# Will this change to a Trainium2 kernel pass its check?

The kernel runs 4 model parts in a row (aimv2, gmlpb, mamba370, rnnt) on the 8 cores of one Trainium2 chip. It is written with Tile and Bass and kept as a source tree under src/, which a build step joins into one file. The check builds it, runs it in the instruction-level simulator with the race detector on, and compares the outputs with a reference. The source before the change passes.

## The change

~~~diff
--- a/src/aimv2/attention.py
+++ b/src/aimv2/attention.py
@@ -69,7 +69,6 @@
         permute(k, range(4))
         k.dve.hold(nc.gpsimd, norm.freed[TILES - 1])
         own = own_rows(k, own_lane)
-        k.pool.hold(nc.gpsimd, k.pool(nc.gpsimd.memset(k["h0"][:], 0.0)))
         rows = vectors.load(k, vector_lane)
         attend.weights(0, 0, lambda j: scores.step(1, 1))
         for b in range(3):
--- a/src/common/consts.py
+++ b/src/common/consts.py
@@ -1,11 +1,10 @@
 from src.common.arena import CONST
-from src.common.dims import ALU, BF16, F32, SEQ, STEPS
+from src.common.dims import ALU, BF16, F32
 PLAN = {
     "ident": (CONST, [128, 128], BF16),
     "ones": (CONST + 256, [128, 128], BF16),
     "causal": (CONST + 512, [128, 128], BF16),
     "identf": (CONST + 768, [128, 128], F32),
-    "sel": (CONST + 1280, [128, STEPS, 32], BF16),
     "eps": (CONST + 2944, [128, 1], F32),
     "fold": (CONST + 2976, [128, 128], F32),
     "fold4": (CONST + 4672, [128, 128], F32),
@@ -43,9 +42,4 @@
     _diagonals(k, "fold4", 0.25, 32)
     _causal(k, "causal")
     _causal(k, "causalf")
-    t, g = k["sel"], k.nc.gpsimd
-    k.pool.hold(g, k.pool(g.memset(t[:], 0.0)))
-    for base in (0, -64):
-        k.pool.hold(g, k.pool(g.affine_select(out=t[:, :, 0:SEQ], in_=t[:, :, 0:SEQ], compare_op=ALU.not_equal, fill=1.0, base=base,
-                                              pattern=[[-SEQ, STEPS], [-1, SEQ]], channel_multiplier=1)))
 
--- a/src/common/vectors.py
+++ b/src/common/vectors.py
@@ -1,18 +1,18 @@
 import concourse.bass as bass
 from src.common.arena import CONST
-from src.common.dims import BF16, F32
+from src.common.dims import BF16, F32, SEQ
 from src.common.pe import flip, flip_out
-FIRST = {"gmlpb_g_a0": 0, "gmlpb_b_a0": 4, "mamba370_g_a": 8, "mamba370_g_o": 16, "taps": 32, "rnnt_g_m": 48, "rnnt_b_m": 52, "rnnt_b_mup": 56}
-ROWS = 72
+FIRST = {"gmlpb_g_a0": 0, "gmlpb_b_a0": 4, "mamba370_g_a": 8, "mamba370_g_o": 16, "taps": 32, "rnnt_g_m": 48, "rnnt_b_m": 52, "rnnt_b_mup": 56, "rnnt_b_in": 72}
+ROWS = 84
 PLAN = {
     "rows": (CONST + 3488, [ROWS, 128], BF16),
-    "cols": (CONST + 3744, [128, ROWS], F32),
+    "cols": (CONST + 1280, [128, ROWS], F32),
     "urows": (CONST + 4032, [16, 96], BF16),
     "ucols": (CONST + 4224, [96, 16], F32),
     "skip": (CONST + 4288, [128, 2], BF16),
     "hdt": (CONST + 4320, [128, 2, 4], BF16),
     "hf": (CONST + 4352, [128, 4], F32),
-    "h0": (CONST + 4384, [128, 128], BF16),
+    "h0": (CONST + 1664, [SEQ, 512], BF16),
     "ghalf": (CONST + 4640, [128, 4], F32),
 }
 def column(k, name, n):
@@ -34,8 +34,7 @@
         lane.dma(start(out=out, in_=ins["mamba370_skip"][h:h + 1].partition_broadcast(64), allow_slow_non_contiguous=True))
     for i, n in enumerate(("dt_bias", "a_log")):
         lane.dma(start(out=k["hdt"][:, i, :], in_=ins[f"mamba370_{n}"].partition_broadcast(128)))
-    for g in range(4):
-        lane.dma(start(out=k["h0"][32 * g:32 * g + 6, :], in_=ins["rnnt_h0"][:, 128 * g:128 * g + 128]))
+    lane.dma(start(out=k["h0"][:], in_=ins["rnnt_h0"]))
     return lane.n
 def turn(k, banks):
     view, c = flip(k, banks[0], k["rows"], ROWS, 1)
--- a/src/mamba370/sequence.py
+++ b/src/mamba370/sequence.py
@@ -65,7 +65,7 @@
         mix.join(3)
         mix.product(3, vd)
         end = mix.finish(1, nc.vector, k.dve)
-        finished(k, ["rrow", "bo", "bmd"], (k.io[0], rows))
+        finished(k, ["bo", "bmd"], (k.io[0], rows))
         finished(k, "send5_0", (k.pool, first))
         finished(k, "send5_1", (k.dve, end))
         first_out(k, 1, k.bank[7])
--- a/src/rnnt/drive.py
+++ b/src/rnnt/drive.py
@@ -1,30 +1,22 @@
-from src.common.dims import A
+from src.common.dims import A, ALU
 from src.common.pe import flip, flip_out, mm
+from src.common.vectors import column
+GATES = (("r", 0, 3), ("n", 2, 5), ("z", 1, 7))
 def drive(k, ready):
-    nc, pe, act, dve = k.nc, k.pe, k.act, k.dve
-    xT, out = k["rxT"], k["drive"]
+    nc, pe, dve, xT = k.nc, k.pe, k.dve, k["rxT"]
     dve.hold(nc.tensor, ready)
-    view, c = flip(k, k.bank[7], k["y2"][0:A, 0:512], A, 4)
+    view, c = flip(k, k.bank[2], k["y2"][0:A, 0:512], A, 4)
     dve.hold(nc.tensor, flip_out(k, xT[:], view, c))
     k.stream.ready(nc.tensor, "rin0", "rin1")
-    for bank, at in ((2, 0), (3, 1)):
-        gates = ((0, 0), (2, 64)) if at == 0 else ((1, 0),)
-        for kt in range(5):
-            for gate, row in gates:
-                ps = k.bank[bank][row:row + A, :]
-                if kt < 4:
-                    last = mm(k, ps, xT[:, kt, :], k[f"rin{kt // 2}"][:, kt % 2, gate, :], kt == 0)
-                else:
-                    last = mm(k, ps, k["ones"][0:1, 0:A], k["rrow"][:, 512 * gate:512 * gate + 512], False, True)
-        c = pe(last)
-        pe.hold(nc.scalar, c)
-        if at == 0:
-            act(nc.scalar.copy(out[0:A, 0, :], k.bank[2][0:A, :]))
-            pe.hold(nc.vector, c)
-            dve(nc.vector.tensor_copy(out[64:64 + A, 0, :], k.bank[2][64:64 + A, :]))
-        else:
-            act(nc.scalar.copy(out[0:A, 1, :], k.bank[3][0:A, :]))
+    bias, done = column(k, "rnnt_b_in", 12), {}
+    for name, gate, bank in GATES:
+        out = k.bank[bank][:, 0:4 * A].rearrange("p (t a) -> p t a", t=4)
+        for t in range(4):
+            for kt in range(4):
+                last = mm(k, out[:, t], k[f"rin{kt // 2}"][:, kt % 2, gate, 128 * t:128 * t + 128], xT[:, kt, :], kt == 0, kt == 3)
+        pe.hold(nc.vector, pe(last))
+        done[name] = dve(nc.vector.tensor_tensor(k[f"drive_{name}"][:], out, bias[:, 4 * gate:4 * gate + 4].unsqueeze(2).to_broadcast([128, 4, A]), ALU.add))
     for h in range(2):
-        k.stream.release(f"rin{h}", pe, c)
-    return [(dve, dve.n), (act, act.n)]
+        k.stream.release(f"rin{h}", pe, pe.n)
+    return done
 
--- a/src/rnnt/last.py
+++ b/src/rnnt/last.py
@@ -1,10 +1,10 @@
 from src.aimv2.down import rest_out
 from src.common.dims import LN_EXP, SIGMOID
-from src.common.pe import Feed, warm
+from src.common.pe import Feed
 from src.common.section import behind, finished, section
 from src.mamba370 import own
+from src.rnnt import loop
 from src.rnnt.drive import drive
-from src.rnnt.loop import loop
 from src.rnnt.mlp import mlp, residual, statistics
 def last(k):
     nc = k.nc
@@ -12,32 +12,32 @@
         nc.scalar.preload_act_table_set(LN_EXP)
         gained, squared = own.gains_out(k)
         k.dve.hold(nc.gpsimd, gained[1])
-        nc.gpsimd.memset(k["trC"][:], 0.0)
-        padded = k.pool(nc.gpsimd.memset(k["hT2"][:], 0.0))
+        padded = k.pool(nc.gpsimd.memset(k["trC"][:], 0.0))
+        state = loop.first(k, k.bank[5])
         first = Feed(own.w_out(k, 0, gained, lambda: k.act.hold(nc.vector, scale), k.bank[2]))
         first.take(8)
         scale = own.sums(k, squared[1], k.bank[1])
         nc.scalar.preload_act_table_set(SIGMOID)
         first.drain()
         ready = k.dve.n
-        ready = drive(k, ready)
+        loop.early(k, state)
+        driven = drive(k, ready)
         k.pool.hold(nc.vector, padded)
         k.stream.issue("rup0")
         k.stream.issue("rdn0")
         half = []
-        rest = Feed(own.w_out(k, 1, gained, lambda: None, k.bank[1]))
-        def between(i, place):
-            if i == 6 and place:
+        rest = Feed(own.w_out(k, 1, gained, lambda: None, k.bank[3]))
+        def between(i):
+            if i == 7:
                 half.append(residual(k, 0, k.dve.n))
-            elif rest.take() < 1:
+            elif not rest.take(2):
                 k.stream.issue("rdn1")
-                warm(k, k.bank[3], 1)
         def after(i):
-            if i == 7:
+            if i == 8:
                 statistics(k, 0, half[0])
-            if i == 0:
+            if i == 1:
                 rest_out(k, k.bank[0])
-        end = loop(k, ready, between, after)
+        end = loop.loop(k, driven, between, after)
         nc.scalar.preload_act_table_set(LN_EXP)
         end = mlp(k, end)
         finished(k, "y3", (k.dve, end))
--- a/src/rnnt/loads.py
+++ b/src/rnnt/loads.py
@@ -17,7 +17,6 @@
 DENSE += [(f"rdn{h}", [128, 8, 512], _plain("rnnt_w_mdown", 0, 512, 1024 * h, 1024 * h + 1024)) for h in range(2)]
 def biases(k, lane):
     start = k.nc.sync.dma_start
-    lane.dma(start(out=k["rrow"][:], in_=k.ins["rnnt_b_in"].unsqueeze(0)))
     for t, name in (("bo", "rnnt_b_o"), ("bmd", "rnnt_b_mdown")):
         for j in range(4):
             lane.dma(start(out=k[t][32 * j:32 * j + 32, :], in_=k.ins[name][128 * j:128 * j + 128].partition_broadcast(32)))
--- a/src/rnnt/loop.py
+++ b/src/rnnt/loop.py
@@ -1,77 +1,71 @@
-from src.common.dims import A, ACT, ALU, SEQ, STEPS
-from src.common.pe import mm
-R, N, Z, TURN = 4, 5, 2, 6
+from src.common.dims import ACT, ALU, SEQ, STEPS
+from src.common.pe import flip, mm
+R, N, Z = 4, 1, 6
 BACK = ((R, 1), (N, 0), (Z, 2))
-DRIVE = {R: (0, 0, 0), N: (64, 0, 128), Z: (0, 1, 0)}
-def turn(k, slot, *terms):
-    nc, pe, dve = k.nc, k.pe, k.dve
-    six = k["ident"][:].rearrange("p (g b) -> p g b", g=4)[:, :, 0:SEQ]
-    out = k.bank[TURN][:, 0:4 * SEQ].rearrange("p (g b) -> p g b", g=4)
-    for i, (term, ready) in enumerate(terms):
-        dve.hold(nc.tensor, ready)
-        last = mm(k, out, term, six, i == 0, i == len(terms) - 1)
-    pe.hold(nc.vector, pe(last))
-    c = dve(nc.vector.tensor_copy(k["hT2"][:, slot % 2, :, 0:SEQ], out))
-    if slot:
-        dve(nc.vector.tensor_copy(k["trC"][:, :, SEQ * (slot - 1):SEQ * slot], out))
-    return c
-def drive_part(k, i, bank, lane, c):
-    row, gate, lo = DRIVE[bank]
-    lane.hold(k.nc.tensor, c)
-    for g in range(4):
-        mm(k, k.bank[bank][32 * g:32 * g + 32, lo:lo + 128], k["sel"][row:row + A, i, :], k["drive"][row:row + A, gate, 128 * g:128 * g + 128], True)
-def loop(k, ready, between, after):
+def _sums(bank):
+    return bank[:, 0:4 * SEQ].rearrange("p (t b) -> p t b", t=4)
+def _slot(t, i):
+    return t[:, :, SEQ * i:SEQ * i + SEQ]
+def _back(k, bank, gate, state, fresh):
+    out = _sums(k.bank[bank])
+    for t in range(4):
+        for kt in range(4):
+            last = mm(k, out[:, t], k[f"rback{kt // 2}"][:, kt % 2, gate, 128 * t:128 * t + 128], state[:, kt, :], fresh and t == kt == 0, kt == 3)
+    return k.pe(last)
+def _drive(k, bank, name, i, start=True):
+    return mm(k, _sums(k.bank[bank]), k["ident"][:], _slot(k[f"drive_{name}"], i), start)
+def first(k, bank):
+    nc, dve = k.nc, k.dve
+    view, c = flip(k, bank, k["h0"][:], SEQ, 4)
+    k.pe.hold(nc.vector, c)
+    dve(nc.vector.tensor_copy(k["h0T"][:], view))
+    return dve(nc.vector.tensor_copy(k["state0"][:], view))
+def early(k, ready):
+    k.dve.hold(k.nc.tensor, ready)
+    k.stream.ready(k.nc.tensor, "rback0", "rback1")
+    return {bank: _back(k, bank, gate, k["h0T"], True) for bank, gate in BACK if bank != N}
+def loop(k, driven, between, after):
     nc, pe, act, dve = k.nc, k.pe, k.act, k.dve
-    state = [k["state0"], k["state1"]]
-    rg, zg, ng, rn, rn2, zh, omz, nt, zhb, ntb = (k[n] for n in ("rg", "zg", "ng", "rn", "rn2", "zh", "omz", "nt", "zhb", "ntb"))
-    first = dve(nc.vector.tensor_copy(state[0][:], k["h0"][:]))
-    flipped = turn(k, 0, (k["h0"][:], first))
-    for lane, c in ready:
-        lane.hold(nc.tensor, c)
-    k.stream.ready(nc.tensor, "rback0", "rback1")
-    for bank in (R, N, Z):
-        drive_part(k, 0, bank, dve, 0)
+    rg, zg, ng, rn, rn2, gap, part = (k[n] for n in ("rg", "zg", "ng", "rn", "rn2", "gap", "part"))
+    read, moved = {}, 0
     for i in range(STEPS):
-        old, new = state[i % 2], state[1 - i % 2]
-        dve.hold(nc.tensor, flipped)
+        old, new = k[f"state{i % 2}"], k[f"state{1 - i % 2}"]
+        state = _slot(k["trC"], i - 1) if i else k["h0T"]
         done = {}
         for bank, gate in BACK:
-            for kt in range(4):
-                for g in range(4):
-                    w = k[f"rback{kt // 2}"][:, kt % 2, gate, 128 * g:128 * g + 128]
-                    last = mm(k, k.bank[bank][32 * g:32 * g + 32, 0:128], k["hT2"][:, i % 2, kt, :], w, False, kt == 3)
-            done[bank] = pe(last)
+            name = {R: "r", Z: "z"}.get(bank)
+            if name and i:
+                act.hold(nc.tensor, read[bank])
+                _drive(k, bank, name, i)
+            dve.hold(nc.tensor, moved)
+            if name and not i:
+                dve.hold(nc.tensor, driven[name])
+                done[bank] = pe(_drive(k, bank, name, 0, False))
+            else:
+                done[bank] = _back(k, bank, gate, state, not name)
         pe.hold(nc.scalar, done[R])
-        r_read = act(nc.scalar.activation(rg[:], k.bank[R][:, 0:128], ACT.Sigmoid))
+        read[R] = act(nc.scalar.activation(rg[:], _sums(k.bank[R]), ACT.Sigmoid))
+        act.hold(nc.vector, read[R])
+        pe.hold(nc.vector, done[N])
+        dve(nc.vector.tensor_tensor(rn[:], rg[:], _sums(k.bank[N]), ALU.mult))
+        dve.hold(nc.vector)
+        c = dve(nc.vector.tensor_tensor(rn2[:], rn[:], _slot(k["drive_n"], i), ALU.add))
+        dve.hold(nc.scalar, c)
+        c = act(nc.scalar.activation(ng[:], rn2[:], ACT.Tanh))
         pe.hold(nc.scalar, done[Z])
-        z_ready = act(nc.scalar.activation(zg[:], k.bank[Z][:, 0:128], ACT.Sigmoid))
-        z_read = act(nc.scalar.activation(omz[:], k.bank[Z][:, 0:128], ACT.Sigmoid, scale=-1.0))
-        act.hold(nc.vector, r_read)
-        pe.hold(nc.vector, done[N])
-        dve(nc.vector.tensor_tensor(rn[:], rg[:], k.bank[N][:, 0:128], ALU.mult))
+        read[Z] = act(nc.scalar.activation(zg[:], _sums(k.bank[Z]), ACT.Sigmoid))
+        act.hold(nc.vector, c)
+        dve(nc.vector.tensor_tensor(gap[:], old[:], ng[:], ALU.subtract))
+        act.hold(nc.vector, read[Z])
         dve.hold(nc.vector)
-        n_read = dve(nc.vector.tensor_tensor(rn2[:], rn[:], k.bank[N][:, 128:256], ALU.add))
-        dve.hold(nc.scalar, n_read)
-        act(nc.scalar.activation(ng[:], rn2[:], ACT.Tanh))
-        act.hold(nc.vector, z_ready)
-        kept = dve(nc.vector.tensor_tensor(zhb[:], zg[:], old[:], ALU.mult))
-        dve(nc.vector.tensor_tensor(zh[:], zg[:], old[:], ALU.mult))
-        act.hold(nc.vector)
-        added = dve(nc.vector.tensor_tensor(ntb[:], ng[:], omz[:], ALU.mult))
-        dve(nc.vector.tensor_tensor(nt[:], ng[:], omz[:], ALU.mult))
+        dve(nc.vector.tensor_tensor(part[:], zg[:], gap[:], ALU.mult))
+        dve.hold(nc.vector)
+        moved = dve(nc.vector.tensor_tensor(_slot(k["trC"], i), ng[:], part[:], ALU.add))
         if i + 1 < STEPS:
-            drive_part(k, i + 1, R, act, r_read)
-        between(i, 0)
-        if i + 1 < STEPS:
-            drive_part(k, i + 1, N, dve, n_read)
-            drive_part(k, i + 1, Z, act, z_read)
-        between(i, 1)
-        flipped = turn(k, i + 1, (zhb[:], kept), (ntb[:], added))
-        if i + 1 < STEPS:
-            dve.hold(nc.vector, added + 1)
-            dve(nc.vector.tensor_tensor(new[:], nt[:], zh[:], ALU.add))
+            dve(nc.vector.tensor_tensor(new[:], ng[:], part[:], ALU.add))
+        between(i)
         after(i)
     for h in range(2):
         k.stream.release(f"rback{h}", pe, pe.n)
-    return dve.n
+    return moved
 
--- a/src/rnnt/plan.py
+++ b/src/rnnt/plan.py
@@ -1,17 +1,13 @@
 from src.common.arena import EXTRA
 from src.common.arena import WORK as W
-from src.common.dims import A, BF16, F32
-from src.rnnt.config import DIM, GATES
+from src.common.dims import A, BF16, F32, SEQ
 PLAN = {
-    "rrow": (EXTRA + 1024, [1, GATES], BF16),
     "rxT": (W + 41760, [128, 4, A], BF16),
-    "drive": (W + 42272, [128, 2, DIM], BF16),
-    "hT2": (W + 45344, [128, 2, 4, 32], BF16),
-    "zhb": (W + 45856, [128, 128], BF16),
-    "ntb": (W + 46112, [128, 128], BF16),
-    "state0": (W + 48160, [128, 128], F32),
-    "state1": (W + 48672, [128, 128], F32),
-    **{n: (W + 49440 + 512 * i, [128, 128], F32) for i, n in enumerate(("rg", "zg", "ng", "rn", "rn2", "zh", "omz", "nt"))},
+    "drive_r": (W + 42272, [128, 4, A], BF16),
+    "drive_z": (W + 42752, [128, 4, A], BF16),
+    "drive_n": (W + 43232, [128, 4, A], F32),
+    "h0T": (W + 44192, [128, 4, SEQ], BF16),
+    **{n: (W + 44256 + 96 * i, [128, 4, SEQ], F32) for i, n in enumerate(("state0", "state1", "rg", "zg", "ng", "rn", "rn2", "gap", "part"))},
     "trC": (W + 53536, [128, 4, 64], BF16),
     "bo": (EXTRA + 4096, [128, 128], BF16),
     "bmd": (EXTRA + 4352, [128, 128], BF16),
~~~

## Review

The diff moves the recurrent loop to a transposed layout and calls mm with start and stop flags, flip and Feed from src/common/pe.py. What do mm, flip, flip_out and Feed do with start, stop and the PSUM region, and what does mm take as defaults?

~~~text
$ cat -n src/common/pe.py | sed -n '1,70p'
1	from src.common.dims import ALU, BF16
2	def mm(k, out, lhsT, rhs, start, stop=False):
3	    return k.nc.tensor.matmul(out, lhsT, rhs, start=start, stop=stop, skip_group_check=True)
4	def flip(k, bank, src, n, tiles, width=128):
5	    step = 1024 // tiles
6	    ps = bank[:].bitcast(BF16).rearrange("p (t n) -> p t n", n=step)
7	    for t in range(tiles):
8	        last = k.nc.tensor.transpose(ps[0:width, t, 0:n], src[:, width * t:width * t + width], k["ident"][0:n, 0:n])
9	    return ps[0:width, :, 0:n], k.pe(last)
10	def flip_out(k, out, view, count, cols=None):
11	    k.pe.hold(k.nc.vector, count)
12	    if cols is None:
13	        return k.dve(k.nc.vector.tensor_copy(out, view))
14	    tiles = view.shape[1]
15	    for t in range(tiles):
16	        c = k.dve(k.nc.vector.tensor_scalar(out[:, t, :], view[:, t, :], cols[:, t:t + 1], cols[:, tiles + t:tiles + t + 1], ALU.mult, ALU.add))
17	    return c
18	class Feed:
19	    def __init__(self, *pieces):
20	        self.queue = list(pieces)
21	    def add(self, *pieces):
22	        self.queue += pieces
23	    def take(self, n=1):
24	        for i in range(n):
25	            while self.queue:
26	                try:
27	                    next(self.queue[0])
28	                    break
29	                except StopIteration:
30	                    self.queue.pop(0)
31	            else:
32	                return i
33	        return n
34	    def drain(self):
35	        while self.take():
36	            pass
37	def warm(k, bank, n, columns=512):
38	    for _ in range(n):
39	        last = k.nc.tensor.matmul(bank[:, 0:columns], k["ones"][:], k["ones"][:, 0:1].to_broadcast([128, columns]), start=True, stop=True)
40	    return k.pe(last)
~~~

Lines 2 to 9 of src/common/pe.py show that mm passes start straight through with stop false by default. The diff places h0 and cols at new CONST offsets and h0T, state0 and the drives at new WORK offsets. Which other tiles of src/ lie at those offsets?

~~~text
$ grep -rnE 'CONST \+ |\(CONST, |(W|WORK) \+ (3[5-9]|4[0-9])[0-9]{3}\b|^(CONST|WORK|EXTRA)|^(A|SEQ|STEPS)\b.*=|^from src.common.arena import WORK' src
src/aimv2/plan.py:3:from src.common.arena import WORK as W
src/aimv2/plan.py:16:    **{f"xn{i}": (W + 36864 + 2048 * i, [128, DIM], BF16) for i in range(XN)},
src/aimv2/plan.py:17:    **{f"xt{i}": (W + 45056 + 2048 * i, [128, DIM], BF16) for i in range(TILES)},
src/aimv2/plan.py:18:    **{f"pT{i}": (W + 38912 + 1024 * i, [128, 512], BF16) for i in range(PT)},
src/aimv2/plan.py:19:    "diag": (W + 47104, [128, 4, 128], BF16),
src/aimv2/plan.py:20:    "nmb0": (W + 48128, [128, 512], BF16),
src/aimv2/plan.py:21:    "nmb1": (W + 49152, [128, 512], BF16),
src/aimv2/plan.py:25:    "mx": (CONST + 5216, [128, 10, 4], F32),
src/aimv2/plan.py:26:    "nm": (CONST + 5376, [128, 10], F32),
src/aimv2/plan.py:27:    "rinv": (CONST + 5440, [128, 12], F32),
src/aimv2/plan.py:39:    "sg0": (W + 39808, [128, 3, OWN], BF16),
src/aimv2/plan.py:40:    "sg1": (W + 40768, [128, 3, OWN], BF16),
src/common/arena.py:5:CONST = 0
src/common/arena.py:7:WORK = 22 * KB
src/common/arena.py:11:EXTRA = RING + SLOT * SLOTS
src/common/dims.py:6:STEPS, SEQ = 10, 6
src/common/dims.py:7:A, B, C, D = 60, 4, 32, 64
src/common/consts.py:4:    "ident": (CONST, [128, 128], BF16),
src/common/consts.py:5:    "ones": (CONST + 256, [128, 128], BF16),
src/common/consts.py:6:    "causal": (CONST + 512, [128, 128], BF16),
src/common/consts.py:7:    "identf": (CONST + 768, [128, 128], F32),
src/common/consts.py:8:    "sel": (CONST + 1280, [128, STEPS, 32], BF16),
src/common/consts.py:9:    "eps": (CONST + 2944, [128, 1], F32),
src/common/consts.py:10:    "fold": (CONST + 2976, [128, 128], F32),
src/common/consts.py:11:    "fold4": (CONST + 4672, [128, 128], F32),
src/common/consts.py:12:    "scrap": (CONST + 5184, [128, 1], F32),
src/common/consts.py:13:    "causalf": (CONST + 5504, [128, 128], F32),
src/common/consts.py:14:    "onef": (CONST + 6016, [128, 1], F32),
src/common/consts.py:15:    "heads": (CONST + 6048, [12, 4], BF16),
src/common/vectors.py:8:    "rows": (CONST + 3488, [ROWS, 128], BF16),
src/common/vectors.py:9:    "cols": (CONST + 3744, [128, ROWS], F32),
src/common/vectors.py:10:    "urows": (CONST + 4032, [16, 96], BF16),
src/common/vectors.py:11:    "ucols": (CONST + 4224, [96, 16], F32),
src/common/vectors.py:12:    "skip": (CONST + 4288, [128, 2], BF16),
src/common/vectors.py:13:    "hdt": (CONST + 4320, [128, 2, 4], BF16),
src/common/vectors.py:14:    "hf": (CONST + 4352, [128, 4], F32),
src/common/vectors.py:15:    "h0": (CONST + 4384, [128, 128], BF16),
src/common/vectors.py:16:    "ghalf": (CONST + 4640, [128, 4], F32),
src/gmlpb/plan.py:2:from src.common.arena import WORK as W
src/gmlpb/plan.py:10:    "gs": (W + 41728, [ABC, HALF], BF16),
(55 lines in all)
~~~

The list stops at 40 of 55 lines; in it the CONST bytes from 1280 to 2944 hold sel alone, and the WORK tiles of mamba370 and rnnt are still unseen. Open hazards: order of the rback slots against rin, banks 3 to 7 still being read, the wait for h0, and bias columns. From the diff of vectors.py: how does it load rows and turn cols?

~~~text
$ cat -n src/common/vectors.py | sed -n '1,70p'
1	import concourse.bass as bass
2	from src.common.arena import CONST
3	from src.common.dims import BF16, F32
4	from src.common.pe import flip, flip_out
5	FIRST = {"gmlpb_g_a0": 0, "gmlpb_b_a0": 4, "mamba370_g_a": 8, "mamba370_g_o": 16, "taps": 32, "rnnt_g_m": 48, "rnnt_b_m": 52, "rnnt_b_mup": 56}
6	ROWS = 72
7	PLAN = {
8	    "rows": (CONST + 3488, [ROWS, 128], BF16),
9	    "cols": (CONST + 3744, [128, ROWS], F32),
10	    "urows": (CONST + 4032, [16, 96], BF16),
11	    "ucols": (CONST + 4224, [96, 16], F32),
12	    "skip": (CONST + 4288, [128, 2], BF16),
13	    "hdt": (CONST + 4320, [128, 2, 4], BF16),
14	    "hf": (CONST + 4352, [128, 4], F32),
15	    "h0": (CONST + 4384, [128, 128], BF16),
16	    "ghalf": (CONST + 4640, [128, 4], F32),
17	}
18	def column(k, name, n):
19	    return k["cols"][:, FIRST[name]:FIRST[name] + n]
20	def load(k, lane):
21	    nc, ins, rows = k.nc, k.ins, k["rows"]
22	    start, pid = nc.gpsimd.dma_start, nc.gpsimd.partition_id()
23	    for name, lo in FIRST.items():
24	        if name != "taps":
25	            src = ins[name].rearrange("(k p) -> k p", p=128)
26	            lane.dma(start(out=rows[lo:lo + src.shape[0], :], in_=src))
27	    taps, lo = ins["mamba370_taps"], FIRST["taps"]
28	    for f in range(2):
29	        lane.dma(start(out=rows[lo + 4 * f:lo + 4 * f + 4, :], in_=taps[:, bass.ds(pid * 256 + 128 * f, 128)]))
30	        lane.dma(start(out=rows[lo + 8 + 4 * f:lo + 12 + 4 * f, :], in_=taps[:, 2048 + 128 * f:2176 + 128 * f]))
31	    lane.dma(start(out=k["urows"][:], in_=ins["gmlpb_b_in0"][0:1536].rearrange("(u p) -> u p", p=96)))
32	    for h in range(4):
33	        out = k["skip"][64 * (h % 2):64 * (h % 2) + 64, h // 2:h // 2 + 1]
34	        lane.dma(start(out=out, in_=ins["mamba370_skip"][h:h + 1].partition_broadcast(64), allow_slow_non_contiguous=True))
35	    for i, n in enumerate(("dt_bias", "a_log")):
36	        lane.dma(start(out=k["hdt"][:, i, :], in_=ins[f"mamba370_{n}"].partition_broadcast(128)))
37	    for g in range(4):
38	        lane.dma(start(out=k["h0"][32 * g:32 * g + 6, :], in_=ins["rnnt_h0"][:, 128 * g:128 * g + 128]))
39	    return lane.n
40	def turn(k, banks):
41	    view, c = flip(k, banks[0], k["rows"], ROWS, 1)
42	    flip_out(k, k["cols"][:].unsqueeze(1), view, c)
43	    view, c = flip(k, banks[1], k["urows"], 16, 1, 96)
44	    flip_out(k, k["ucols"][:].unsqueeze(1), view, c)
~~~

The diff has the tensor engine call stream.ready for rback0 and rback1 before rin0 and rin1. Where are these slots issued, in what order, and which lines define ready, release and issue?

~~~text
$ grep -rnE 'rback|rin0|rin\{|"rin|stream\.issue|rup0|rdn0|rdn1|def (issue|ready|release)|SLOTS|vectors\.|rnnt_b_in' src
src/aimv2/plan.py:27:    "rinv": (CONST + 5440, [128, 12], F32),
src/aimv2/dense.py:19:        k.stream.issue("wpg")
src/aimv2/dense.py:29:                vectors.turn(k, k.bank[6:8])
src/aimv2/dense.py:31:                k.stream.issue(ISSUE[g])
src/aimv2/attention.py:28:        k.stream.issue("up4")
src/aimv2/attention.py:73:        rows = vectors.load(k, vector_lane)
src/aimv2/attention.py:89:        finished(k, list(vectors.PLAN), (vector_lane, rows))
src/aimv2/attend.py:42:            k.dve(nc.vector.reciprocal(k["rinv"][:, 4 * b + 2 * h:4 * b + 2 * h + 2], self.acc[h][:].rearrange("p (t f) -> p t f", t=2)[:, :, 128]))
src/aimv2/attend.py:47:            last = nc.scalar.activation(k["mixn"][:, t, :], out, ACT.Copy, scale=k["rinv"][:, 4 * b + t:4 * b + t + 1])
src/common/arena.py:10:SLOTS = 14
src/common/arena.py:11:EXTRA = RING + SLOT * SLOTS
src/common/stream.py:1:from src.common.arena import RING, SLOT, SLOTS
src/common/stream.py:7:        self.lane = [Lane(k.tc, f"slot{s}") for s in range(SLOTS)]
src/common/stream.py:25:    def issue(self, upto):
src/common/stream.py:34:    def ready(self, engine, *names):
src/common/stream.py:38:    def release(self, name, lane, count, last=True):
src/gmlpb/dense_out.py:19:        k.stream.issue("down12")
src/gmlpb/spatial.py:20:                    k.stream.issue("down10")
src/mamba370/sequence.py:18:        k.stream.issue("rback0")
src/mamba370/sequence.py:20:        k.stream.issue("mwo10")
src/mamba370/sequence.py:59:        k.stream.issue("mwo11")
src/rnnt/drive.py:9:    k.stream.ready(nc.tensor, "rin0", "rin1")
src/rnnt/drive.py:16:                    last = mm(k, ps, xT[:, kt, :], k[f"rin{kt // 2}"][:, kt % 2, gate, :], kt == 0)
src/rnnt/drive.py:28:        k.stream.release(f"rin{h}", pe, c)
src/rnnt/last.py:25:        k.stream.issue("rup0")
src/rnnt/last.py:26:        k.stream.issue("rdn0")
src/rnnt/last.py:33:                k.stream.issue("rdn1")
src/rnnt/loop.py:31:    k.stream.ready(nc.tensor, "rback0", "rback1")
src/rnnt/loop.py:41:                    w = k[f"rback{kt // 2}"][:, kt % 2, gate, 128 * g:128 * g + 128]
src/rnnt/loop.py:75:        k.stream.release(f"rback{h}", pe, pe.n)
src/rnnt/mlp.py:57:    k.stream.ready(nc.tensor, "rup0", "rup1", "rdn0", "rdn1")
src/rnnt/mlp.py:91:    for name in ("rwo", "rup0", "rup1", "rdn0", "rdn1"):
src/rnnt/loads.py:13:GATES = [(f"rin{h}", [128, 2, 3, 512], _gates("rnnt_w_in", h, [(0, 0, 3)])) for h in range(2)]
src/rnnt/loads.py:14:GATES += [(f"rback{h}", [128, 2, 3, 512], _gates("rnnt_w_back", h, [(0, 2, 1), (1, 0, 2)])) for h in range(2)]
src/rnnt/loads.py:20:    lane.dma(start(out=k["rrow"][:], in_=k.ins["rnnt_b_in"].unsqueeze(0)))
~~~

The diff of vectors.py places rnnt_b_in at rows 72 to 83 of rows, so at columns 72 to 83 of cols, and attention.py line 89 finishes those tiles on the vector lane. src/mamba370/sequence.py line 18 issues up to rback0, with mwo10 and mwo11 after it. From src/common/stream.py, named by the last grep: in what order are slots issued, and what does ready wait on?

~~~text
$ cat -n src/common/stream.py | sed -n '1,50p'
1	from src.common.arena import RING, SLOT, SLOTS
2	from src.common.lanes import Lane
3	from src.common.section import finished
4	class Stream:
5	    def __init__(self, k, loads, slots):
6	        self.k, self.loads, self.next = k, loads, 0
7	        self.lane = [Lane(k.tc, f"slot{s}") for s in range(SLOTS)]
8	        self.slot = {load[0]: s for load, s in zip(loads, slots, strict=True)}
9	        self.holder, self.freed = {}, set()
10	        self.credit, self.arrival = {}, {}
11	        k.lanes += self.lane
12	        k.loose |= set(self.lane)
13	    def restart(self):
14	        self.credit, self.arrival = {}, {}
15	    def take(self, engine):
16	        name, shape, _ = self.loads[self.next]
17	        s = self.slot[name]
18	        old = self.holder.get(s)
19	        assert old is None or old in self.freed, f"{name} would overwrite {old}, which is still in use"
20	        for lane, count in self.credit.pop(s, ()):
21	            lane.hold(engine, count)
22	        self.holder[s] = name
23	        self.next += 1
24	        return self.k.place(name, RING + SLOT * s, shape)
25	    def issue(self, upto):
26	        k = self.k
27	        while upto not in self.holder.values() or self.holder[self.slot[upto]] != upto:
28	            name, _, parts = self.loads[self.next]
29	            t, lane = self.take(k.nc.sync), self.lane[self.slot[name]]
30	            for where, src in parts(k):
31	                lane.dma(k.nc.sync.dma_start(out=t[where], in_=src))
32	            self.arrival[name] = lane.n
33	            finished(k, name, (lane, lane.n))
34	    def ready(self, engine, *names):
35	        for name in names:
36	            if name in self.arrival:
37	                self.lane[self.slot[name]].hold(engine, self.arrival[name])
38	    def release(self, name, lane, count, last=True):
39	        s = self.slot[name]
40	        arrived = [(self.lane[s], self.arrival[name])] if name in self.arrival else []
41	        finished(self.k, name, *arrived, (lane, count))
42	        if last:
43	            self.credit[s] = ((lane, count),)
44	            self.freed.add(name)
~~~

The diff changes the finished list in src/mamba370/sequence.py and the banks used at the start of src/rnnt/last.py. Where do rback and mwo slots get issued, and with which lanes are the tiles finished?

~~~text
$ cat -n src/mamba370/sequence.py | sed -n '1,80p'
1	from src.aimv2.down import first_out, first_sums, rest_sums
2	from src.common.pe import Feed
3	from src.common.section import behind, finished, section
4	from src.mamba370 import link
5	from src.mamba370.mix import Mix
6	from src.mamba370.project import Project, in_order
7	from src.mamba370.steps import running_sum, softplus, step_sizes
8	from src.rnnt.loads import biases
9	EXP = "exp_and_others"
10	def sequence(k):
11	    nc = k.nc
12	    with section(k, "mamba_sequence"):
13	        p = Project(k, k.bank[1:3], k.bank[3:5])
14	        for lane, c in in_order(k):
15	            lane.hold(nc.tensor, c)
16	        ready = step_sizes(k, k.bank[6])
17	        k.pe.hold(nc.sync)
18	        k.stream.issue("rback0")
19	        rows = biases(k, k.io[0])
20	        k.stream.issue("mwo10")
21	        nc.scalar.preload_act_table_set(EXP)
22	        p.tile(2, nc.vector, k.dve)
23	        ready = softplus(k, ready)
24	        p.tile(3, nc.scalar, k.act)
25	        p.tile(0, nc.vector, k.dve)
26	        mix = Mix(k, [k.bank[5], k.bank[6]], running_sum(k, ready, k.bank[6], k.bank[0]))
27	        k.pool.hold(nc.tensor)
28	        p.conv(2)
29	        p.tile(1, nc.scalar, k.act)
30	        mix.spread(0)
31	        p.conv(3)
32	        mix.fade(0)
33	        mix.spread(1)
34	        p.conv(0)
35	        got, copied = link.links(k, [(k.dve, p.u[3]), (k.act, mix.rows), *p.evac.values()], [k.bank[1], k.bank[2], k.bank[0]])
36	        p.conv(1)
37	        finished(k, "pre", (k.pe, k.pe.n))
38	        mix.spread(2)
39	        first_sums(k, 1, k.bank[7], 8)
40	        mix.fade(1)
41	        mix.join(0)
42	        k.dve.hold(nc.tensor, got)
43	        k.act.hold(nc.tensor, copied)
44	        vd = link.values(k, p.u[1], k.bank[1])
45	        gated = p.gate(0, k.bank[2])
46	        rest = Feed(rest_sums(k, k.bank[0], 0, 22))
47	        rest.take(2)
48	        mix.acc = k.bank[3:5]
49	        mix.product(0, vd)
50	        mix.fade(2)
51	        mix.spread(3)
52	        mix.join(1)
53	        rest.take(2)
54	        mix.product(1, vd)
55	        mix.fade(3)
56	        k.dve.hold(nc.tensor, gated)
57	        p.gate(1, k.bank[2])
58	        k.stream.release("wf", k.pe, k.pe.n)
59	        k.stream.issue("mwo11")
60	        mix.join(2)
61	        first = mix.finish(0, nc.gpsimd, k.pool)
62	        rest.take(2)
63	        mix.product(2, vd)
64	        rest.take(2)
65	        mix.join(3)
66	        mix.product(3, vd)
67	        end = mix.finish(1, nc.vector, k.dve)
68	        finished(k, ["rrow", "bo", "bmd"], (k.io[0], rows))
69	        finished(k, "send5_0", (k.pool, first))
70	        finished(k, "send5_1", (k.dve, end))
71	        first_out(k, 1, k.bank[7])
72	        behind(k)
73	        rest.drain()
~~~

The diff has the new section start read h0 and write early banks. How do section, finished and behind in src/common/section.py, imported by src/rnnt/last.py in the diff, place waits and releases?

~~~text
$ cat -n src/common/section.py | sed -n '1,80p'
1	from contextlib import contextmanager
2	@contextmanager
3	def section(k, name):
4	    for lane in k.lanes:
5	        lane.restart()
6	    k.stream.restart()
7	    k.used, k.early, done = {}, {}, {}
8	    with k.tc.tile_critical(name=name, done=done):
9	        yield
10	        ends = [(lane, lane.n) for lane in k.lanes if lane.n and lane not in k.loose]
11	        for tensor_name, tensor in k.used.items():
12	            for lane, count in k.early.get(tensor_name, ends):
13	                done.setdefault((lane.sem, count), []).append(tensor[:])
14	        for lane in k.lanes:
15	            if lane.n:
16	                done.setdefault((lane.sem, lane.n), [])
17	    k.used = None
18	def finished(k, names, *at):
19	    for n in [names] if isinstance(names, str) else names:
20	        k.early[n] = at
21	def behind(k):
22	    t = k["scrap"]
23	    k.dve(k.nc.vector.memset(t[0:1, 0:1], 0.0))
24	    k.act(k.nc.scalar.copy(t[32:33, 0:1], k["eps"][32:33, :]))
25	    if k.pool.n:
26	        k.pool.hold(k.nc.gpsimd)
27	        k.pool(k.nc.gpsimd.memset(t[64:65, 0:1], 0.0))
~~~

Lines 25 to 39 of src/common/stream.py issue strictly in list order, and sequence.py issues rback0 before mwo10. Lines 11 to 13 of src/common/section.py enter each used tile in done, under the counts given to finished or else the section's end counts. Hazards: rback1 issued too late for loop.early, WORK neighbours of 42272 to 45120, banks 3 to 7. Where is the load list joined, and which WORK tiles start near those offsets?

~~~text
$ grep -rnE 'W \+ (3[4-9]|4[0-9])[0-9]{3}|Stream\(|GATES \+|\bGATES\b.*(\+|=)|DENSE|LOADS|loads\.|def place|_gates\(' src
src/main.py:25:    k.stream = Stream(k, schedule.LOADS, schedule.SLOT)
src/aimv2/plan.py:12:    "garows": (W + 34400, [8, 128], BF16),
src/aimv2/plan.py:13:    "ga": (W + 34400 + 256, [128, 8], F32),
src/aimv2/plan.py:14:    "stats1": (W + 34688, [128, 2, 16], F32),
src/aimv2/plan.py:15:    "junk": (W + 34816, [128, DIM], BF16),
src/aimv2/plan.py:16:    **{f"xn{i}": (W + 36864 + 2048 * i, [128, DIM], BF16) for i in range(XN)},
src/aimv2/plan.py:17:    **{f"xt{i}": (W + 45056 + 2048 * i, [128, DIM], BF16) for i in range(TILES)},
src/aimv2/plan.py:18:    **{f"pT{i}": (W + 38912 + 1024 * i, [128, 512], BF16) for i in range(PT)},
src/aimv2/plan.py:19:    "diag": (W + 47104, [128, 4, 128], BF16),
src/aimv2/plan.py:20:    "nmb0": (W + 48128, [128, 512], BF16),
src/aimv2/plan.py:21:    "nmb1": (W + 49152, [128, 512], BF16),
src/aimv2/plan.py:39:    "sg0": (W + 39808, [128, 3, OWN], BF16),
src/aimv2/plan.py:40:    "sg1": (W + 40768, [128, 3, OWN], BF16),
src/aimv2/attend.py:49:    def place(self, b):
src/schedule.py:13:LOADS = [*gmlpb_loads.POSITION, *aimv2_loads.FIRST, *mamba_loads.W_IN, *aimv2_loads.DOWN[0], *gmlpb_loads.W_IN, *gmlpb_loads.W_OUT,
src/schedule.py:14:         *aimv2_loads.DOWN[1], *mamba_loads.W_OUT[0], *rnnt_loads.GATES, *mamba_loads.W_OUT[1], *rnnt_loads.DENSE]
src/common/kit.py:26:    def place(self, name, offset, shape, dtype=BF16):
src/common/arena.py:18:    def place(self, name, offset, shape, dtype=BF16):
src/gmlpb/plan.py:10:    "gs": (W + 41728, [ABC, HALF], BF16),
src/gmlpb/plan.py:11:    "bs": (W + 44800, [ABC, HALF], BF16),
src/gmlpb/plan.py:12:    "brow": (W + 47872, [128, HALF], BF16),
src/mamba370/plan.py:6:    "dtap": (W + 41728, [128, 16, 128], BF16),
src/mamba370/plan.py:18:    "run3": (W + 47872, [12, T], BF16),
src/mamba370/plan.py:19:    "th0": (W + 49920, [128, T], BF16),
src/rnnt/config.py:1:DIM, GATES = 512, 1536
src/rnnt/plan.py:7:    "rxT": (W + 41760, [128, 4, A], BF16),
src/rnnt/plan.py:8:    "drive": (W + 42272, [128, 2, DIM], BF16),
src/rnnt/plan.py:9:    "hT2": (W + 45344, [128, 2, 4, 32], BF16),
src/rnnt/plan.py:10:    "zhb": (W + 45856, [128, 128], BF16),
src/rnnt/plan.py:11:    "ntb": (W + 46112, [128, 128], BF16),
src/rnnt/plan.py:12:    "state0": (W + 48160, [128, 128], F32),
src/rnnt/plan.py:13:    "state1": (W + 48672, [128, 128], F32),
src/rnnt/plan.py:14:    **{n: (W + 49440 + 512 * i, [128, 128], F32) for i, n in enumerate(("rg", "zg", "ng", "rn", "rn2", "zh", "omz", "nt"))},
src/rnnt/loads.py:2:def _gates(name, h, order):
src/rnnt/loads.py:13:GATES = [(f"rin{h}", [128, 2, 3, 512], _gates("rnnt_w_in", h, [(0, 0, 3)])) for h in range(2)]
src/rnnt/loads.py:14:GATES += [(f"rback{h}", [128, 2, 3, 512], _gates("rnnt_w_back", h, [(0, 2, 1), (1, 0, 2)])) for h in range(2)]
src/rnnt/loads.py:15:DENSE = [("rwo", [128, 4, 512], _plain("rnnt_w_o", 0, 512, 0, 512))]
src/rnnt/loads.py:16:DENSE += [(f"rup{h}", [128, 4, 1024], _plain("rnnt_w_mup", 1024 * h, 1024, 0, 512)) for h in range(2)]
src/rnnt/loads.py:17:DENSE += [(f"rdn{h}", [128, 8, 512], _plain("rnnt_w_mdown", 0, 512, 1024 * h, 1024 * h + 1024)) for h in range(2)]
src/build.py:181:    def place(name):
~~~

Lines 13 to 14 of src/schedule.py put rnnt GATES before W_OUT[1], so rback1 is issued on the way to mwo10; that order is settled. The new WORK tiles from 42272 to 45120 lie inside dtap, 41728 plus 4096 bytes. How does src/common/kit.py, shown to define place, track tile and bank use, so that a later section waits?

~~~text
$ cat -n src/common/kit.py | sed -n '1,70p'
1	from src.common.arena import Arena
2	from src.common.dims import BF16
3	from src.common.lanes import Lane
4	class Banks:
5	    def __init__(self, k):
6	        self.k = k
7	    def __getitem__(self, b):
8	        if isinstance(b, slice):
9	            return [self[i] for i in range(8)[b]]
10	        if self.k.used is not None:
11	            self.k.used[f"bank{b}"] = self.k.arena.bank[b]
12	        return self.k.arena.bank[b]
13	class Kit:
14	    def __init__(self, tc, ins, outs, plans):
15	        self.tc, self.nc = tc, tc.nc
16	        self.ins, self.outs = {n: t[:] for n, t in ins.items()}, [o[:] for o in outs]
17	        self.arena = Arena(tc.nc)
18	        self.bank = Banks(self)
19	        self.plan = {n: p for plan in plans for n, p in plan.items()}
20	        self.kept, self.used = {}, None
21	        self.core = tc.nc.sync.partition_id()
22	        self.pe, self.act, self.dve, self.pool = self.engine_lanes = [Lane(tc, n) for n in ("pe", "act", "dve", "pool")]
23	        self.io = [Lane(tc, f"io{i}") for i in range(16)]
24	        self.lanes = [*self.engine_lanes, *self.io]
25	        self.loose = set(self.io)
26	    def place(self, name, offset, shape, dtype=BF16):
27	        t = self.kept[name] = self.arena.place(name, offset, shape, dtype)
28	        if self.used is not None:
29	            self.used[name] = t
30	        return t
31	    def __getitem__(self, name):
32	        if name not in self.kept:
33	            return self.place(name, *self.plan[name])
34	        if self.used is not None:
35	            self.used[name] = self.kept[name]
36	        return self.kept[name]
~~~

Lines 7 to 12 and 26 to 36 of src/common/kit.py record each bank and tile touched in a section, so they join its end counts or the counts given to finished. Open: whether one start flag in a matmul of loop.py serves all four column groups, and whether start per group in drive.py spoils finished groups. What do the docs say of start and the zero region?

~~~text
$ grep -rnE 'pending|zero.?region|start=True|start flag|`start`|start_tensor|accumulat' docs
(library or docs, not printed)
~~~

Lines 153 to 159 of docs/trainium-docs/engines/06-advanced-details.md, and 13 to 14 of memories/02-psum.md, say start clears the has_written bits, not the data, of the output's bank in the quadrants that the matmul writes; that settles _back unless another start hits banks 1, 4 or 6 amid a sum, and in drive.py each group is complete before the next start. The diff still calls residual and statistics inside the loop: which banks and holds does src/rnnt/mlp.py use?

~~~text
$ cat -n src/rnnt/mlp.py | sed -n '1,75p'
1	from src.common.dims import ACT, ALU, BF16
2	from src.common.pe import mm, warm
3	from src.common.norms import moments, rstd
4	from src.common.vectors import column
5	HALF = 30
6	BANK = (7, 0)
7	def residual(k, h, ready):
8	    k.dve.hold(k.nc.tensor, ready)
9	    k.stream.ready(k.nc.tensor, "rwo")
10	    for kt in range(-1, 4):
11	        for j in range(4):
12	            out, cols = k.bank[BANK[h]][32 * j:32 * j + 32, 0:128], slice(128 * j, 128 * j + 128)
13	            if kt < 0:
14	                last = mm(k, out, k["ident"][0:64, HALF * h:HALF * h + 32], k["y2"][:, cols], True)
15	            else:
16	                last = mm(k, out, k["trC"][:, kt, HALF * h:HALF * h + 32], k["rwo"][:, kt, cols], False, kt == 3)
17	    return k.pe(last)
18	def statistics(k, h, count):
19	    nc, dve, x3, st = k.nc, k.dve, k["x3"], k["rstats"]
20	    k.pe.hold(nc.vector, count)
21	    c = dve(nc.vector.tensor_tensor(x3[:, h, :], k.bank[BANK[h]][:, 0:128], k["bo"][:], ALU.add))
22	    return moments(k, st[:, 2 * h:2 * h + 2], st[:, 8 + 6 * h:14 + 6 * h], [(dve, c, x3[:, h, :])])
23	def norm(k):
24	    nc, pe, act, dve, st = k.nc, k.pe, k.act, k.dve, k["rstats"]
25	    rows = st[:, 0:4].rearrange("p (h s) -> p s h", s=2)
26	    mean, spread = st[:, 4:6], st[:, 6:8]
27	    warm(k, k.bank[3], 2)
28	    dve.hold(nc.tensor)
29	    c = pe(nc.tensor.matmul(k.bank[1][:, 0:2], k["fold4"][:], rows[:, 0], start=True, stop=True))
30	    warm(k, k.bank[3], 2)
31	    pe.hold(nc.vector, c)
32	    dve(nc.vector.tensor_copy(mean, k.bank[1][:, 0:2]))
33	    dve.hold(nc.vector)
34	    dve(nc.vector.tensor_tensor(spread, rows[:, 0], mean, ALU.subtract))
35	    dve.hold(nc.vector)
36	    dve(nc.vector.tensor_tensor(spread, spread, spread, ALU.mult))
37	    dve.hold(nc.vector)
38	    dve.hold(nc.tensor, dve(nc.vector.tensor_tensor(spread, spread, rows[:, 1], ALU.add)))
39	    c = pe(nc.tensor.matmul(k.bank[1][:, 0:2], k["fold4"][:], spread, start=True, stop=True))
40	    warm(k, k.bank[3], 3)
41	    act.hold(nc.vector, rstd(k, st[:, 20:22], k.bank[1][:, 0:2], [(pe, c)]))
42	    ps = k.bank[7][:].bitcast(BF16)
43	    for h in range(2):
44	        c = dve(nc.vector.tensor_scalar(k["rhn"][:, h, :], k["x3"][:, h, :], st[:, 4 + h:5 + h], st[:, 20 + h:21 + h], ALU.subtract, ALU.mult))
45	        dve.hold(nc.tensor, c)
46	        last = nc.tensor.transpose(ps[:, 128 * h:128 * h + 128], k["rhn"][:, h, :], k["ident"][:])
47	    c = pe(last)
48	    warm(k, k.bank[3], 3)
49	    g, b = column(k, "rnnt_g_m", 4), column(k, "rnnt_b_m", 4)
50	    view = ps[:, 0:256].rearrange("p (h j t) -> p j h t", h=2, j=4)
51	    pe.hold(nc.vector, c)
52	    for j in range(4):
53	        c = dve(nc.vector.tensor_scalar(k["rhT"][:, j], view[:, j], g[:, j:j + 1], b[:, j:j + 1], ALU.mult, ALU.add))
54	    return c
55	def up(k, ready):
56	    nc, pe, act, dve, bias = k.nc, k.pe, k.act, k.dve, column(k, "rnnt_b_mup", 16)
57	    k.stream.ready(nc.tensor, "rup0", "rup1", "rdn0", "rdn1")
58	    done = []
59	    for g in range(4):
60	        bank = k.bank[2 + g]
61	        for i in range(4):
62	            f = 4 * g + i
63	            for kt in range(4):
64	                dve.hold(nc.tensor, ready - 3 + kt)
65	                last = nc.tensor.matmul(bank[:, 64 * i:64 * i + 64], k[f"rup{f // 8}"][:, kt, 128 * (f % 8):128 * (f % 8) + 128], k["rhT"][:, kt], start=kt == 0, stop=kt == 3)
66	        c = pe(last)
67	        out = k["rhid"][:, 4 * g:4 * g + 4, :]
68	        if g % 2:
69	            pe.hold(nc.vector, c)
70	            dve.hold(nc.vector)
71	            dve(nc.vector.tensor_tensor(k["rtmp"][:], bank[:, 0:256].rearrange("p (i t) -> p i t", i=4), bias[:, 4 * g:4 * g + 4].unsqueeze(2).to_broadcast([128, 4, 64]), ALU.add))
72	            dve.hold(nc.vector)
73	            done.append((dve, dve(nc.vector.tensor_scalar(out, k["rtmp"][:], 0.0, None, ALU.max))))
74	        else:
75	            pe.hold(nc.scalar, c)
~~~

Lines 6 and 7 to 22 of src/rnnt/mlp.py put residual in banks 7 and 0 after a DVE hold; lines 27 to 30 warm bank 3 with no hold of its own, now also the bank of the second w_out. Open: how many pieces does w_out yield, who evacuates its bank, and who reads that of sums?

~~~text
$ grep -rnE '^def |yield|bank|hold\(|range\(|k\.(dve|act|pool|pe)\(|release\(|ready\(|finished\(|ident|"y2|"y3|return' src/mamba370/own.py
7:def norm_in(k, ready, bank):
9:    dve.hold(nc.vector, ready)
11:    act.hold(nc.vector, rstd(k, st[0:AB, 1:2], st[0:AB, 0:1], [(dve, c)]))
13:    dve.hold(nc.tensor, c)
14:    view, c = flip(k, bank, k["hn"][:], AB, 4)
15:    return flip_out(k, k["send4"][:], view, c)
16:def gains_out(k):
17:    nc, g = k.nc, column(k, "mamba370_g_o", 16).rearrange("p (c f) -> p f c", f=2)
19:    for f in range(2):
21:        gained.append(k.dve(nc.vector.tensor_tensor(k["mg"][:, f], m[:], g[:, f].unsqueeze(2).to_broadcast([128, 8, AB]), ALU.mult)))
22:        squared.append(k.act(nc.scalar.activation(k["sq"][:, f], m[:], ACT.Square)))
23:    return gained, squared
24:def sums(k, squared, bank):
26:    k.act.hold(nc.tensor, squared)
27:    for q in range(16):
28:        last = nc.tensor.matmul(bank[0:AB, 0:1], k["sq"][:, q // 8, q % 8, :], k["ones"][:, 0:1], start=q == 0, stop=q == 15)
30:    finished(k, "sq", (k.act, squared), (pe, c))
31:    pe.hold(nc.vector, c)
32:    c = k.dve(nc.vector.tensor_scalar(st[0:AB, 4:5], bank[0:AB, 0:1], 1 / INNER, None, ALU.mult))
33:    return rstd(k, st[0:AB, 5:6], st[0:AB, 4:5], [(k.dve, c)])
34:def w_out(k, n, gained, scale, bank):
36:    for q in range(16):
38:            k.dve.hold(nc.tensor, gained[q // 8])
39:            k.stream.ready(nc.tensor, f"mwo{n}0", f"mwo{n}1")
41:        last = nc.tensor.matmul(bank[0:AB, :], k["mg"][:, q // 8, q % 8, :], k[f"mwo{n}{tile // 8}"][:, tile % 8, :], start=q == 0, stop=q == 15)
44:            for h in range(2):
45:                k.stream.release(f"mwo{n}{h}", pe, c)
46:            pe.hold(nc.vector, c)
48:            c = k.dve(nc.vector.scalar_tensor_tensor(k["y2"][:, 512 * n:512 * n + 512], bank[0:AB, :], k["mstats"][0:AB, 5:6], k["y1"][0:AB, :], ALU.mult, ALU.add))
49:            finished(k, "y2", (k.dve, c))
50:        yield
~~~

The grep showed 16 pieces from w_out, evacuated by the vector engine at the last piece, and sums read by the vector engine at line 32; it did not show rest_out. Takes of two at steps 0 to 6 and 8 consume 14 plus 2 pieces, so step 9 issues rdn1. Does the changed kernel pass the check?

## Verdict

1. The change transposes the recurrence, drops sel and rrow, moves cols and h0, and computes the first R and Z products before drive.
2. Memory: sel held CONST 1280 to 1920. cols ends at 1280 + 84*4 = 1616, h0 at 1664 + 512*2 = 2688, below eps at 2944. The new WORK tiles end at 44256 + 9*96 = 45120, inside dtap (41728 + 4096 bytes) and before the next old rnnt tile.
3. Slots: schedule.py lines 13 to 14 put rback before mwo10, so sequence.py line 20 issues rback1 before the section. rdn1 is issued at step 9, after w_out released mwo10 and mwo11 at step 8.
4. Accumulation weighs most: the PSUM page says start clears the bits, not the data, of the output's bank in the quadrants that the matmul writes. One start in _back therefore serves four groups, and the later drive matmul adds at step 0.
5. Banks: bank 1's sums read precedes driven["r"], which the tensor engine holds before N. Bank 3's readers in drive and the second w_out are covered by the held driven["r"] and end. Residual's bank 7 follows driven["z"]. R and Z hold read; N holds moved.
6. h0: the vectors finish on their full DMA count; the section wait for banks and h0 on each engine is likely, as Tile's code was not read.
7. Still open: rest_out, moved one step later, was not read; a fault there is unlikely.

Forecast: passes.

## The check

~~~text
tile_stack_aimv2_gmlpb_mamba370_rnnt.py: 49 modules, 1942 lines
Relative error of output 0 in the simulator: 3.386e-03
Relative error of output 1 in the simulator: 5.366e-03
Relative error of output 2 in the simulator: 7.172e-03
Relative error of output 3 in the simulator: 8.438e-03
1 passed
~~~

## What the pass rests on

The changed kernel passed, with relative errors from 3.386e-03 to 8.438e-03. The wait chosen is dve.hold(nc.tensor, moved) in src/rnnt/loop.py of the diff, which stands between the new state in trC and the recurrent products that read it. What does the check report when that line alone is taken out?

The tensor engine's hold on moved orders its reads of the trC slot of step i - 1 after the vector engine's write of that slot, and its rewrite of bank 1 after the read for rn. At step 7 residual, called from between, also holds the tensor engine on a vector count that covers that step's write. The tensor holds on read[R], read[Z] and driven in src/rnnt/loop.py do not cover the write: read[R] and read[Z] are scalar engine counts reached before it, and driven, held at step 0, is a vector count from drive. Without the hold on moved, the products of step 1 can start while the vector engine has not written slot 0, so the race detector should find tensor reads of trC that nothing orders with the writes.

~~~diff
--- a/src/rnnt/loop.py
+++ b/src/rnnt/loop.py
@@ -37,7 +37,6 @@
             if name and i:
                 act.hold(nc.tensor, read[bank])
                 _drive(k, bank, name, i)
-            dve.hold(nc.tensor, moved)
             if name and not i:
                 dve.hold(nc.tensor, driven[name])
                 done[bank] = pe(_drive(k, bank, name, 0, False))
~~~

Data race: the build should succeed and the simulator should stop with a RaceCondition between the tensor engine and the vector engine, likely on trC at step 1, in _back against the write counted as moved; bank 1 is a less likely place.

~~~text
tile_stack_aimv2_gmlpb_mamba370_rnnt.py: 49 modules, 1941 lines
E   concourse.bass_interp.WorkerRaceCondition: Worker process crashed during simulation: 1 (exit code 1), 2 (exit code 1), 3 (exit code 1), 4 (exit code 1), 5 (exit code 1), 6 (exit code 1), 7 (exit code 1), 8 (exit code 1)
E   Worker 1 raised bass_rust.RaceCondition: Single-core race (core 0)
E   READ(timed_kernel/trC_2783) without proper synchronization with prior op WRITE(timed_kernel/trC_2783) which is Pool instruction #99, but this READ is only synchronized with Pool instructions through #98.
E   Prior Instruction I-2784 :  PL Memset wait:S[DMAHOSTGEN2_88]>=48 out=[dt.bfloat16@timed_kernel/trC_2783_set:[[256, 128], [1, 256]]] mode=Const constant=0  update:S[pool]++1 layer=timed_kernel
E   Current Instruction I-3000 :  PE Matmult out=[dt.float32@bank4_set:[[512, 128], [1, 6]]] in=[dt.bfloat16@timed_kernel/trC_2783_set:[[256, 128], [1, 6]], dt.bfloat16@timed_kernel/rback0_2400_set+512:[[3072, 128], [1, 128]]] start_tensor_calc=False stop_tensor_calc=False tile_size=(128, 128) tile_position=(0, 0)  layer=timed_kernel
E   Prior WRITE AP: PhysicalAccessPattern(ap=[[256, 128], [1, 256]], offset=0, dtype=dt.bfloat16, dynamic_ap_info=None, memref='timed_kernel/trC_2783', memsetref='timed_kernel/trC_2783_set', shape_register=None, bass_ap=None)
E   Current READ AP: PhysicalAccessPattern(ap=[[256, 128], [1, 6]], offset=0, dtype=dt.bfloat16, dynamic_ap_info=None, memref='timed_kernel/trC_2783', memsetref='timed_kernel/trC_2783_set', shape_register=None, bass_ap=None)
E   Shadow view of prior WRITE:2095
E   Shadow view of current READ:2182
E   Prior Instruction Traceback:
E     File "test_sim_stack_aimv2_gmlpb_mamba370_rnnt.py", line 1161, in test_tile_stack_aimv2_gmlpb_mamba370_rnnt
E       _rtest()
E     File "test_sim_stack_aimv2_gmlpb_mamba370_rnnt.py", line 867, in test_tile_stack_aimv2_gmlpb_mamba370_rnnt
E       _ret = tile_stack_aimv2_gmlpb_mamba370_rnnt_kernel(tc, ins, outs)
E     File "src/main.py:26, in tile_stack_aimv2_gmlpb_mamba370_rnnt_kernel
E       schedule__run(k)
E     File "src/schedule.py:37, in schedule__run
E       rnnt_last__last(k)
E     File "src/rnnt/last.py:15, in rnnt_last__last
E       padded = k.pool(nc.gpsimd.memset(k["trC"][:], 0.0))
E   Current Instruction Traceback:
E     File "test_sim_stack_aimv2_gmlpb_mamba370_rnnt.py", line 1161, in test_tile_stack_aimv2_gmlpb_mamba370_rnnt
E       _rtest()
E     File "test_sim_stack_aimv2_gmlpb_mamba370_rnnt.py", line 867, in test_tile_stack_aimv2_gmlpb_mamba370_rnnt
E       _ret = tile_stack_aimv2_gmlpb_mamba370_rnnt_kernel(tc, ins, outs)
E     File "src/main.py:26, in tile_stack_aimv2_gmlpb_mamba370_rnnt_kernel
E       schedule__run(k)
E     File "src/schedule.py:37, in schedule__run
E       rnnt_last__last(k)
E     File "src/rnnt/last.py:40, in rnnt_last__last
E       end = rnnt_loop__loop(k, driven, between, after)
E     File "src/rnnt/loop.py:44, in rnnt_loop__loop
E       done[bank] = rnnt_loop___back(k, bank, gate, state, not name)
E     File "src/rnnt/loop.py:13, in rnnt_loop___back
E       last = common_pe__mm(k, out[:, t], k[f"rback{kt // 2}"][:, kt % 2, gate, 128 * t:128 * t + 128], state[:, kt, :], fresh and t == kt == 0, kt == 3)
E     File "src/common/pe.py:3, in common_pe__mm
E       return k.nc.tensor.matmul(out, lhsT, rhs, start=start, stop=stop, skip_group_check=True)
E   caused by RuntimeError: in instruction I-3000: OpDebugInfo(OpDebugInfoData { op_name: None, tensorizer_id: None, filename: Some("tile_stack_aimv2_gmlpb_mamba370_rnnt.py"), lineno: Some(279), bass_funcname: Some("common_pe__mm"), kernel_name: Some("test_tile_stack_aimv2_gmlpb_mamba370_rnnt:timed_kernel"), 
E   (The other workers' errors are in this exception's `raised`, and on stderr.)
1 failed
~~~

## Why

In src/rnnt/last.py Pool clears trC, and after drive the vector engine holds on that count, padded. In src/rnnt/loop.py its later writes of trC slots count as moved. At step 1 the tensor engine's hold on moved thus orders the trC reads in _back after the vector write and, through padded, after the memset. With that line out, the run ended in RaceCondition: a matmul into bank 4 read trC unsynchronized with the memset of last.py line 15; with it in, the check passed. The printed report names that pair, not the vector write; the runs do not isolate banks, start flags or memory offsets.

In the versions that passed, tensor reads of trC stood behind a hold on a vector count reached after the vector engine's hold on padded; without the loop's hold on moved, the run raced on trC.

Read before the verdict: src/common/pe.py:1-70, src/common/vectors.py:1-70, src/common/stream.py:1-50, src/mamba370/sequence.py:1-80, src/common/section.py:1-80, src/common/kit.py:1-70, src/rnnt/mlp.py:1-75.
